# Will this change to a Trainium2 kernel pass its check?

The kernel runs 3 model parts in a row (granite350, mixerl, yuan) on the 8 cores of one Trainium2 chip. It is written with Tile and Bass and kept as a source tree under src/, which a build step joins into one file. The check builds it, runs it in the instruction-level simulator with the race detector on, and compares the outputs with a reference. The source before the change passes.

## The change

~~~diff
--- a/src/granite350/attention.py
+++ b/src/granite350/attention.py
@@ -9,10 +9,10 @@
 def run(S, nc, k):
     m, c, ar = k.g, k.consts, k.arena
     k.attn = st = State()
+    warm.keep(S, nc, k, 6, 8)
     for q, mark in enumerate(keys.turn(S, nc, k, 0, 4)):
         st.ready[q] = [mark]
     warm.keep(S, nc, k, 6, 6)
-    rotated = (S.pool, S.pool.mark(query.combine(nc.gpsimd, k, 1)))
     st.vx_ready = keys.values(S, nc, k)
     for t in scores.ORDER:
         scores.unit(S, nc, k, 0, t)
@@ -22,25 +22,30 @@
     for kv in range(4):
         units = [lambda t=t: scores.unit(S, nc, k, kv + 1, t) for t in scores.ORDER]
         if kv == 0:
-            between = units + nothing + [lambda: scores.rows(S, nc, k, 1)]
+            between = nothing + units + [lambda: (scores.rows(S, nc, k, 1), project(S, nc, k))]
         elif kv == 1:
-            between = [lambda: second(S, nc, k, rotated)] + units + [lambda: scores.rows(S, nc, k, 2)]
+            between = [lambda: turn(S, nc, k)] + units + [lambda: scores.rows(S, nc, k, 2)]
         elif kv == 2:
             between = units + nothing + [lambda: scores.rows(S, nc, k, 3)]
         else:
             between = nothing + [lambda: flip(S, nc, k, 0)] + 4 * nothing
         probs.head(S, nc, k, kv, between)
     nc.scalar.preload_act_table(ACT.Silu)
-    S.leave(S.pe, m.kall, m.kT, m.qT, m.mrow, m.vx, m.qr, m.mixN, c.ident, c.mask, c.maskT, c.zeros, *m.p)
+    S.leave(S.pe, m.hT, k.stream.tiles["w_q1"], m.kall, m.kT, m.qT, m.mrow, m.vx, m.qr, m.mixN, c.ident, c.mask, c.maskT, c.zeros, *m.p)
     S.leave(S.act, m.kT, m.qT, *m.p)
-    S.leave(S.dve, m.kT, m.qT, m.mrow, m.mixN, m.mixT, m.small)
+    S.leave(S.dve, m.kT, m.qT, m.mrow, m.mixN, m.mixT, m.small, m.rope_a, m.rope_b, k.cos, k.sin)
     S.leave(S.pool, m.qr, m.rope_a, m.rope_b)
-def second(S, nc, k, rotated):
+def project(S, nc, k):
+    st = k.attn
+    S.pe.wait(S.dve, st.max_done[6])
+    st.rotated = query.second(S, nc, k, 1)
+    st.bank1 = S.dve.n
+def turn(S, nc, k):
     st = k.attn
     S.pe.wait(S.dve, st.max_done[7])
     marks = keys.turn(S, nc, k, 1, 0)
-    marks += [query.turn(S, nc, k, kv, kv, rotated) for kv in (2, 3)]
-    st.ready[2] = st.ready[3] = marks
+    marks += [query.turn(S, nc, k, kv, kv, st.rotated) for kv in (2, 3)]
+    st.ready[2] = st.ready[3] = [*marks, (S.dve, st.bank1)]
 def flip(S, nc, k, kp):
     m, c, st = k.g, k.consts, k.attn
     S.pe.wait(S.dve, st.max_done[15])
--- a/src/granite350/mixout.py
+++ b/src/granite350/mixout.py
@@ -7,16 +7,16 @@
     m, c, ar, st = k.g, k.consts, k.arena, k.attn
     S.pe.wait(S.act, st.exp_done[19])
     done = []
-    for kp in range(2):
-        wo = k.stream.tiles[f"w_o{kp}"]
-        if kp:
+    for kp, n in ((0, 0), (1, None), (0, 1), (1, 0), (1, 1)):
+        if n is None:
             flip(S, nc, k, 1)
+            continue
         for mark in st.mix_ready[kp]:
             S.pe.wait(*mark)
-        for n in range(2):
-            for g in range(4):
-                last = nc.tensor.matmul(ar.bank(4 + n), lhsT=m.mixT[:, kp, g, :], rhs=wo[:, g, 512 * n : 512 * n + 512], start=kp + g == 0, stop=kp == 1 and g == 3)
-            done += [S.pe.mark(last)] * kp
+        wo = k.stream.tiles[f"w_o{kp}"]
+        for g in range(4):
+            last = nc.tensor.matmul(ar.bank(4 + n), lhsT=m.mixT[:, kp, g, :], rhs=wo[:, g, 512 * n : 512 * n + 512], start=kp + g == 0, stop=kp == 1 and g == 3)
+        done += [S.pe.mark(last)] * kp
     S.leave(S.pe, *[k.stream.tiles[f"w_o{n}"] for n in range(2)])
     rows, flips = [], []
     for n in range(2):
--- a/src/granite350/plan.py
+++ b/src/granite350/plan.py
@@ -46,8 +46,9 @@
     for q, n in enumerate(("w_k", "w_v")):
         kv.append((w[n].rearrange("(h p k) n -> p h (k n)", h=2, k=4), lambda t, q=q: t[:, q].rearrange("p (h k) n -> p h (k n)", h=2)))
     stream.add("wkv", [128, 2, 8, 256], kv)
-    for h in range(2):
-        stream.add(f"w_q{h}", [128, 4, 1024], [(rows("w_q", h), lambda t: t[:])])
+    for n in range(2):
+        parts = [(rows("w_q", h, slice(512 * n, 512 * n + 512)), lambda t, h=h: t[:, 4 * h : 4 * h + 4, :]) for h in range(2)]
+        stream.add(f"w_q{n}", [128, 8, 512], parts)
     wo = w["w_o"].rearrange("(kp kv g e) n -> kp kv e g n", kp=2, kv=2, g=4)
     for kp in range(2):
         stream.add(f"w_o{kp}", [128, 4, 1024], [(wo[kp, kv], lambda t, kv=kv: t[64 * kv : 64 * kv + 64]) for kv in range(2)])
--- a/src/granite350/query.py
+++ b/src/granite350/query.py
@@ -1,31 +1,28 @@
 from src.common import transpose, warm
+from src.common.matmul import accumulate
 from src.common.types import BF
 from src.granite350 import rope
-def project(S, nc, k):
+def first(S, nc, k):
     m, ar = k.g, k.arena
-    done = {}
-    for h in range(2):
-        wq = k.stream.tiles[f"w_q{h}"]
-        for i in range(4):
-            for n in range(2):
-                last = nc.tensor.matmul(ar.bank(n), lhsT=m.hT[:, 4 * h + i, :], rhs=wq[:, i, 512 * n : 512 * n + 512], start=h + i == 0, stop=h == 1 and i == 3)
-                if h == 1 and i == 3:
-                    done[n] = S.pe.mark(last)
-    warm.keep(S, nc, k, 5, 12)
-    S.dve.wait(S.pe, done[0])
-    S.dve.settle(products(nc, k, 0))
+    S.dve.wait(S.pe, project(S, nc, k, 0, 0))
+    warm.keep(S, nc, k, 5, 16)
+    S.dve.settle(products(nc, k, 0, 0))
     ready = (S.dve, S.dve.mark(combine(nc.vector, k, 0)))
     for kv in range(2):
         turn(S, nc, k, kv, 6 + kv, ready)
-    S.dve.wait(S.pe, done[1])
-    S.dve.mark(products(nc, k, 1))
-    k.consts.turn_rows(S, nc, ar.bank(4))
-    S.leave(S.pe, m.hT, m.qr, k.consts.ident, k.consts.zeros, ar.pairs[0], ar.pairs[2], ar.pairs[3], *[k.stream.tiles[f"w_q{n}"] for n in range(2)])
-    S.leave(S.dve, m.rope_a, m.rope_b, m.qr, m.qT, m.small, k.cos, k.sin, k.consts.cols, ar.pairs[0], ar.pairs[2], ar.pairs[3])
+    S.leave(S.pe, m.hT, m.qr, k.consts.ident, k.consts.zeros, ar.pairs[0], ar.pairs[2], ar.pairs[3], k.stream.tiles["w_q0"])
+    S.leave(S.dve, m.rope_a, m.rope_b, m.qr, m.qT, m.small, k.cos, k.sin, ar.pairs[0], ar.pairs[3])
     S.leave(S.act, m.qT, ar.pairs[3])
-def products(nc, k, n):
+def second(S, nc, k, bank):
+    S.dve.wait(S.pe, project(S, nc, k, 1, bank))
+    S.pool.wait(S.dve, S.dve.mark(products(nc, k, 1, bank)))
+    return S.pool, S.pool.mark(combine(nc.gpsimd, k, 1))
+def project(S, nc, k, n, bank):
+    wq = k.stream.tiles[f"w_q{n}"]
+    return accumulate(S, nc, k.arena.bank(bank), [(k.g.hT[:, i, :], wq[:, i, :]) for i in range(8)])
+def products(nc, k, n, bank):
     half = slice(512 * n, 512 * n + 512)
-    return rope.products(nc, k, k.arena.bank(n), k.g.rope_a[:, half], k.g.rope_b[:, half])
+    return rope.products(nc, k, k.arena.bank(bank), k.g.rope_a[:, half], k.g.rope_b[:, half])
 def combine(eng, k, n):
     half = slice(512 * n, 512 * n + 512)
     return rope.combine(eng, k.g.qr[:, half], k.g.rope_a[:, half], k.g.rope_b[:, half])
--- a/src/mixerl/channels.py
+++ b/src/mixerl/channels.py
@@ -6,11 +6,12 @@
 def norm(S, nc, k, tiles):
     m, c, ar = k.m, k.consts, k.arena
     stats = {j: m.small[:, 16 * j : 16 * j + 16] for j in tiles}
+    power = {}
     for j in tiles:
         S.pool.wait(S.dve, norms.mean_var(S, nc, m.x2full[:, :, j, :], stats[j]))
-    var = m.small[:, 16 * tiles[0] : 16 * tiles[-1] + 16].rearrange("p (j s) -> p j s", s=16)[:, :, 13]
-    S.dve.wait(S.pool, norms.rsqrt(S, nc, var, var, 1.0, C.EPS, c.half[:].broadcast_to((128, len(tiles)))))
+        power[j] = norms.rsqrt(S, nc, stats[j][:, 13:14], stats[j][:, 13:14], 1.0, C.EPS, c.half[:])
     for j in tiles:
+        S.dve.wait(S.pool, power[j])
         h = S.dve.mark(norms.apply(nc, m.hj[j][:].rearrange("p (c f) -> p c f", c=8), m.x2full[:, :, j, :], stats[j]))
         S.pe.wait(S.dve, h)
         out = ar.bank(NORM_BANKS[j]).bitcast(BF)
--- a/src/schedule.py
+++ b/src/schedule.py
@@ -57,23 +57,24 @@
         rows = (nc.sync, c.raw, k.sems["rows"], list(c.row_loads()))
         own = [(nc.sync, tile, k.sems[n], [(tile[:], src[:].unsqueeze(0).broadcast_to((128, 128)))]) for n, (tile, src) in k.rows.items()]
         cos, sin = (front.own_rows(k, n, t) for n, t in (("cos", k.cos), ("sin", k.sin)))
-        k.stream.batch(gains[0], front.own_rows(k, "x", g.x), "wkv", cos, sin, "w_q1", gains[1], rows, *own)
+        k.stream.batch(gains[0], front.own_rows(k, "x", g.x), "wkv", cos, sin, "w_q0")
         with k.beats.section("granite_front") as S:
             front.run(S, nc, k)
         ex.send(g.kall[:], g.kr[:], repeat="R (j i) f -> S (R i) j f", sizes={"i": 16})
         ex.send(g.vall[:], g.v[:], repeat="R (j i) f -> S (R i) j f", sizes={"i": 16})
         with k.beats.section("granite_query") as S:
-            query.project(S, nc, k)
-        k.stream.batch("y_in1", behind=(g.kall, g.vall))
+            query.first(S, nc, k)
+        k.stream.batch("w_q1", "w_o1", gains[1], rows, *own, "y_in1", behind=(g.kall, g.vall))
         with k.beats.section("granite_own") as S:
             attention.run(S, nc, k)
             mixout.run(S, nc, k)
             mlp.own(S, nc, k)
         ex.pair(g.xr[:], g.xo[:])
         k.stream.batch("y_in3")
-        fold(k, 0, 2, "pool")
         with k.beats.section("granite_other") as S:
             mlp.carry(k)
+            S.act.wait(S.dve, c.turn_rows(S, nc, k.arena.bank(3)))
+            yuan_fold.run(S, nc, k, (0, 1), S.pool, nc.gpsimd)
             mlp.hidden(S, nc, k, 1, lambda: yuan_fold.run(S, nc, k, (2, 3), S.dve, nc.vector))
             mlp.down(S, nc, k)
         ex.pair(g.got[:], g.part[:])
@@ -103,7 +104,7 @@
         with k.beats.section("mixer_second_up") as S:
             channels.second_up(S, nc, k)
         fold(k, 7, 8, "dve")
-        waiting(k, 6, 16)
+        waiting(k, 6, 40)
         with k.beats.section("mixer_output0") as S:
             output.run(S, nc, k, 0)
         ex.send(flat(m.y1[0]), m.y1o[0][:].rearrange("p j f -> p (j f)"), repeat="R p f -> S p R f")
~~~

## Review

Nothing has been printed yet beyond the change itself. The change splits w_q by columns, moves the second half of the query projection into attention, and moves turn_rows to granite_other. Which stages, streams and batches does src/schedule.py set up around these lines?

~~~text
$ cat -n src/schedule.py | sed -n '1,80p'
1	from contextlib import ExitStack
2	from types import SimpleNamespace
3	import concourse.bass as bass
4	from src.common.arena import CONST, RECV, Arena, Region
5	from src.common.consts import Consts
6	from src.common.exchange import Exchange
7	from src.common.section import Beats
8	from src.common.stream import Stream
9	from src.common import warm
10	from src.common.types import BF
11	from src.granite350 import attention, front, mixout, mlp, query
12	from src.granite350 import config as granite_config
13	from src.granite350 import plan as granite_plan
14	from src.mixerl import channels, hand, output, tokens
15	from src.mixerl import fold as mixer_fold
16	from src.mixerl import plan as mixer_plan
17	from src.yuan import fold as yuan_fold
18	from src.yuan import hidden
19	from src.yuan import norm as yuan_norm
20	from src.yuan import output as yuan_output
21	from src.yuan import plan as yuan_plan
22	def setup(tc, ins, stack):
23	    nc = tc.nc
24	    k = SimpleNamespace(nc=nc)
25	    k.arena = ar = Arena(nc, stack)
26	    k.w = {n.removeprefix("granite350_"): v for n, v in ins.items() if n.startswith("granite350_")}
27	    mw = {n.removeprefix("mixerl_"): v for n, v in ins.items() if n.startswith("mixerl_")}
28	    yw = {n.removeprefix("yuan_"): v for n, v in ins.items() if n.startswith("yuan_")}
29	    k.pid_sp, k.pid_pool = nc.sync.partition_id(), nc.gpsimd.partition_id()
30	    k.g, k.m, k.y = granite_plan.tensors(ar), mixer_plan.tensors(ar), yuan_plan.tensors(ar)
31	    region = Region(ar, CONST, RECV)
32	    k.consts = c = Consts(region, granite_config.BIG)
33	    k.cos, k.sin = region("cos", [128, 32], BF, 2), region("sin", [128, 32], BF, 2)
34	    k.g_t, k.b_t, k.b_dn = (region(n, [128, 128], BF, 2) for n in ("g_t", "b_t", "b_dn"))
35	    k.b_c16 = region("b_c16", [128, 8], BF, 2)
36	    k.rows = {"g_t": (k.g_t, mw["g_t0"]), "b_t": (k.b_t, mw["b_t0"]), "b_dn": (k.b_dn, mw["b_c0down"])}
37	    k.g_a, k.g_m = (c.gain(k.w[n], granite_plan.ORDER) for n in ("g_a", "g_m"))
38	    k.g_c, k.b_c = (c.gain(mw[n], "(p k) -> p k") for n in ("g_c0", "b_c0"))
39	    k.b_tu, k.b_td, k.b_up, k.g_y = (c.turned(v) for v in (mw["b_tu0"], mw["b_td0"], mw["b_c0up"], yw["g_m"]))
40	    k.ss1, k.r1, k.ss2, k.r2 = (k.g.small[:, i : i + 1] for i in range(4))
41	    k.stream = Stream(ar, tc)
42	    granite_plan.loads(k.stream, k.w)
43	    mixer_plan.loads(k.stream, mw)
44	    yuan_plan.loads(k.stream, yw)
45	    k.beats = Beats(tc)
46	    k.sems = {n: tc.alloc_semaphore(f"in_{n}") for n in ("x", "cos", "sin", "gains", "late", "rows", *k.rows)}
47	    return k
48	def run(tc, ins, outs):
49	    nc = tc.nc
50	    with ExitStack() as stack:
51	        k = setup(tc, ins, stack)
52	        g, m, y, c = k.g, k.m, k.y, k.consts
53	        buffers = [g.kall, g.vall, g.xr, g.got, m.xt, m.ht, m.x2full, *m.got, *m.y1, *y.got, y.y0, *y.y2]
54	        stack.enter_context(tc.manual_schedule())
55	        ex = Exchange(tc, stack, buffers, 16)
56	        gains = [(eng, c.gains[i], k.sems[n], list(c.gain_loads(2 * i, 2 * i + 2))) for i, (eng, n) in enumerate(((nc.scalar, "gains"), (nc.sync, "late")))]
57	        rows = (nc.sync, c.raw, k.sems["rows"], list(c.row_loads()))
58	        own = [(nc.sync, tile, k.sems[n], [(tile[:], src[:].unsqueeze(0).broadcast_to((128, 128)))]) for n, (tile, src) in k.rows.items()]
59	        cos, sin = (front.own_rows(k, n, t) for n, t in (("cos", k.cos), ("sin", k.sin)))
60	        k.stream.batch(gains[0], front.own_rows(k, "x", g.x), "wkv", cos, sin, "w_q1", gains[1], rows, *own)
61	        with k.beats.section("granite_front") as S:
62	            front.run(S, nc, k)
63	        ex.send(g.kall[:], g.kr[:], repeat="R (j i) f -> S (R i) j f", sizes={"i": 16})
64	        ex.send(g.vall[:], g.v[:], repeat="R (j i) f -> S (R i) j f", sizes={"i": 16})
65	        with k.beats.section("granite_query") as S:
66	            query.project(S, nc, k)
67	        k.stream.batch("y_in1", behind=(g.kall, g.vall))
68	        with k.beats.section("granite_own") as S:
69	            attention.run(S, nc, k)
70	            mixout.run(S, nc, k)
71	            mlp.own(S, nc, k)
72	        ex.pair(g.xr[:], g.xo[:])
73	        k.stream.batch("y_in3")
74	        fold(k, 0, 2, "pool")
75	        with k.beats.section("granite_other") as S:
76	            mlp.carry(k)
77	            mlp.hidden(S, nc, k, 1, lambda: yuan_fold.run(S, nc, k, (2, 3), S.dve, nc.vector))
78	            mlp.down(S, nc, k)
79	        ex.pair(g.got[:], g.part[:])
80	        k.stream.batch("y_in7")
~~~

schedule.py lines 60 to 74 show the batches by last tile name and the separate pool fold that the change merges into granite_other. How does the stream choose tiles, queues and slots for a batch, and what does behind do?

~~~text
$ cat -n src/common/stream.py | sed -n '1,80p'
1	from src.common.arena import SLOT, SLOTS
2	from src.common.types import BF
3	RINGS = 16
4	class Stream:
5	    def __init__(self, arena, tc):
6	        self.tc, self.nc, self.arena, self.n, self.batches = tc, tc.nc, arena, 0, 0
7	        self.sems = [tc.alloc_semaphore(f"ring{i}") for i in range(RINGS)]
8	        self.plan, self.tiles = [], {}
9	    def add(self, name, shape, parts):
10	        self.plan.append((name, shape, parts))
11	    def batch(self, *items, behind=()):
12	        self.batches += 1
13	        done = {}
14	        with self.tc.tile_critical(name=f"stream{self.batches}", done=done):
15	            if behind:
16	                self.nc.sync.keepalive_nop([self.nc.sync.lower_ap(b[:]) for b in behind])
17	            for item in items:
18	                for eng, tile, sem, copies in self._upto(item) if isinstance(item, str) else [item]:
19	                    for out, src in copies:
20	                        eng.dma_start(out=out, in_=src).then_inc(sem, 16)
21	                    done.setdefault((sem, 16 * len(copies)), []).extend([tile[:], *(b[:] for b in behind)])
22	                    behind = ()
23	    def _upto(self, last):
24	        name = None
25	        while name != last:
26	            name, shape, parts = self.plan[self.n]
27	            tile = self.tiles[name] = self.arena.place(name, shape, BF, SLOT * (self.n % SLOTS))
28	            yield self.nc.sync, tile, self.sems[self.n % RINGS], [(part(tile), src) for src, part in parts]
29	            self.n += 1
~~~

stream.py lines 11 to 29 show slots taken modulo SLOTS and behind attached to the first load of the batch, now w_q1. The sizes of SLOT, SLOTS and the banks are still unknown. Where does the arena put the slots, the banks and the other regions?

~~~text
$ cat -n src/common/arena.py | sed -n '1,80p'
1	from src.common.types import F32, U8
2	SLOT, SLOTS = 8192, 13
3	RING, CONST, RECV, WORK = 0, 106496, 110592, 163328
4	END = 212832
5	CELLS = dict(
6	    x=2048, y0=2048, hT=2048, rope_a=4096, rope_b=4096, kr=512, v=512, qr=2048, vx=4160, kT=8192, qT=4096, p=4096,
7	    mixT=2048, mixN=2048, small=512, small2=512, xs=2080, xo=2080, part=2048,
8	)
9	class Arena:
10	    def __init__(self, nc, stack):
11	        self.nc = nc
12	        self.base = -(-nc.sbuf_base // 32) * 32
13	        stack.enter_context(nc.sbuf_tensor("arena", [128, END], U8))
14	        at, self.cells = WORK, {}
15	        for name, size in CELLS.items():
16	            self.cells[name] = (at, at + size)
17	            at += size
18	        assert at <= END, at
19	        self.pairs = [nc.alloc_psum_tensor(f"pair{i}", [128, 1024], F32) for i in range(4)]
20	    def place(self, name, shape, dtype, offset):
21	        return self.nc.alloc_sbuf_tensor_at(name, list(shape), dtype, offset=self.base + offset)
22	    def cell(self, cell, name, shape, dtype, at=0, wide=False):
23	        a, b = self.cells[cell]
24	        size = 4 if dtype == F32 else 2
25	        for d in shape[1:]:
26	            size *= d
27	        assert wide or a + at + size <= b, (name, at, size)
28	        return self.place(name, shape, dtype, a + at)
29	    def bank(self, i):
30	        return self.pairs[i // 2][:, 512 * (i % 2) : 512 * (i % 2) + 512]
31	class Region:
32	    def __init__(self, arena, start, end):
33	        self.arena, self.at, self.end = arena, start, end
34	    def __call__(self, name, shape, dtype, size):
35	        n = size
36	        for d in shape[1:]:
37	            n *= d
38	        t = self.arena.place(name, shape, dtype, self.at)
39	        self.at += -(-n // 32) * 32
40	        assert self.at <= self.end, (name, self.at, self.end)
41	        return t
~~~

Stream._upto places each stream tile in the arena by its index, so the order of the stream.add calls matters. Which tiles does the granite plan add, and with what shapes?

~~~text
$ cat -n src/granite350/plan.py | sed -n '1,80p'
1	from types import SimpleNamespace
2	from src.common.arena import RECV
3	from src.common.types import BF, F32
4	ORDER = "(h p k) -> p h k"
5	def tensors(ar):
6	    def at(cell, name, shape, dtype=BF, at=0):
7	        return ar.cell(cell, "g_" + name, shape, dtype, at)
8	    return SimpleNamespace(
9	        x=at("x", "x", [128, 1024]),
10	        y0=at("y0", "y0", [128, 1024]),
11	        hT=at("hT", "hT", [128, 8, 128]),
12	        rope_a=at("rope_a", "rope_a", [128, 1024], F32),
13	        rope_b=at("rope_b", "rope_b", [128, 1024], F32),
14	        kr=at("kr", "kr", [128, 256]),
15	        v=at("v", "v", [128, 256]),
16	        qr=at("qr", "qr", [128, 1024]),
17	        vx=at("vx", "vx", [128, 8, 4, 65]),
18	        kT=at("kT", "kT", [128, 4, 8, 128]),
19	        qT=at("qT", "qT", [128, 4, 8, 4, 16]),
20	        p=[at("p", f"p{i}", [128, 512], at=1024 * i) for i in range(4)],
21	        mixT=at("mixT", "mixT", [128, 2, 4, 128]),
22	        mixN=at("mixN", "mixN", [128, 2, 4, 2, 64]),
23	        small=at("small", "small", [128, 64], F32),
24	        mrow=at("small", "mrow", [128, 16], at=256),
25	        junk0=at("mixT", "junk0", [128, 1024]),
26	        x1=at("rope_a", "x1", [128, 1024], F32),
27	        hidT=at("rope_b", "hidT", [128, 4, 4, 128]),
28	        x1b=at("qr", "x1b", [128, 1024]),
29	        xs=at("xs", "xs", [128, 1024]),
30	        xo=at("xo", "xo", [128, 1026]),
31	        sg=[at("p", f"sg{i}", [128, 512], F32, 2048 * i) for i in range(2)],
32	        hid=[at("mixN", f"hid{i}", [128, 512], at=1024 * i) for i in range(2)],
33	        junk=at("qT", "junk", [128, 1024]),
34	        part=at("part", "part", [128, 1024]),
35	        xr=ar.place("g_xr", [128, 1026], BF, RECV + 36352),
36	        got=ar.place("g_got", [128, 1024], BF, RECV + 36352 + 2080),
37	        kall=ar.place("g_kall", [128, 8, 256], BF, RECV),
38	        vall=ar.place("g_vall", [128, 8, 256], BF, RECV + 4096),
39	    )
40	def tile(x, t):
41	    return x.rearrange("p (h c k) -> p h k c", h=2, k=4)[:, t // 4, t % 4, :]
42	def loads(stream, w):
43	    def rows(name, h, cols=slice(0, 1024)):
44	        return w[name].rearrange("(h p k) n -> p h k n", h=2, k=4)[:, h, :, cols]
45	    kv = []
46	    for q, n in enumerate(("w_k", "w_v")):
47	        kv.append((w[n].rearrange("(h p k) n -> p h (k n)", h=2, k=4), lambda t, q=q: t[:, q].rearrange("p (h k) n -> p h (k n)", h=2)))
48	    stream.add("wkv", [128, 2, 8, 256], kv)
49	    for h in range(2):
50	        stream.add(f"w_q{h}", [128, 4, 1024], [(rows("w_q", h), lambda t: t[:])])
51	    wo = w["w_o"].rearrange("(kp kv g e) n -> kp kv e g n", kp=2, kv=2, g=4)
52	    for kp in range(2):
53	        stream.add(f"w_o{kp}", [128, 4, 1024], [(wo[kp, kv], lambda t, kv=kv: t[64 * kv : 64 * kv + 64]) for kv in range(2)])
54	    for name in ("w_gate", "w_up"):
55	        for h in range(2):
56	            stream.add(f"{name}{h}", [128, 4, 1024], [(rows(name, h), lambda t: t[:])])
57	    down = w["w_down"].rearrange("(f p k) n -> f p k n", f=2, k=4)
58	    for f in range(2):
59	        stream.add(f"w_down{f}", [128, 4, 1024], [(down[f], lambda t: t[:])])
~~~

The schedule moves gains[1], rows and the own rows behind the gathers and moves turn_rows to bank 3. What does Consts.turn_rows read, write and mark, and which tiles hold the results?

~~~text
$ cat -n src/common/consts.py | sed -n '1,80p'
1	import concourse.bass as bass
2	from src.common.types import ALU, BF, F32
3	class Consts:
4	    def __init__(self, region, big):
5	        self.big = big
6	        self.ident = region("ident", [128, 128], BF, 2)
7	        self.ident32 = region("ident32", [128, 128], F32, 4)
8	        self.tri = region("tri", [128, 128], BF, 2)
9	        self.maskT = region("maskT", [128, 2, 128], BF, 2)
10	        self.mask = region("mask", [128, 2, 128], BF, 2)
11	        self.half = region("half", [128, 1], F32, 4)
12	        self.zeros = region("zeros", [128, 256], BF, 2)
13	        self.raw = region("raw", [32, 128], BF, 2)
14	        self.gains = [region(f"gains{i}", [128, 16], BF, 2) for i in range(2)]
15	        self.cols = region("cols", [128, 64], F32, 4)
16	        self.gain_parts, self.row_parts = [], []
17	    def gain(self, src, order):
18	        i = len(self.gain_parts)
19	        self.gain_parts.append((self.gains[i // 2][:, 8 * (i % 2) : 8 * (i % 2) + 8], src.rearrange(order, p=128, k=8 if "h" not in order else 4)))
20	        return self.cols[:, 8 * i : 8 * i + 8]
21	    def turned(self, src):
22	        at, n = sum(b - a for a, b, _ in self.row_parts), src.shape[0] // 128
23	        self.row_parts.append((at, at + n, src))
24	        return self.cols[:, 32 + at : 32 + at + n]
25	    def gain_loads(self, a, b):
26	        for dst, src in self.gain_parts[a:b]:
27	            yield dst.rearrange("p (h k) -> p h k", h=2) if len(src.shape) == 3 else dst, src
28	    def row_loads(self):
29	        for a, b, src in self.row_parts:
30	            yield self.raw[a:b, :], src.rearrange("(k p) -> k p", p=128)
31	    def build(self, S, nc, pid):
32	        p, g, big = S.pool, nc.gpsimd, self.big
33	        p.settle(g.memset(self.ident[:], 0.0))
34	        ident = p.mark(g.affine_select(out=self.ident[:], in_=self.ident[:], compare_op=ALU.not_equal, fill=1.0, base=0, pattern=[[-1, 128]], channel_multiplier=1))
35	        g.memset(self.half[:], -0.5)
36	        g.memset(self.maskT[:, 0, :], 0.0)
37	        p.settle(g.memset(self.tri[:], 0.0))
38	        g.memset(self.maskT[:, 1, :], big)
39	        p.settle(g.affine_select(out=self.tri[:], in_=self.tri[:], compare_op=ALU.is_ge, fill=big, base=0, pattern=[[1, 128]], channel_multiplier=-1))
40	        own = self.tri[:, bass.ds(pid * 16, 16)].unsqueeze(1).broadcast_to((128, 4, 16))
41	        for b in range(2):
42	            mask = g.tensor_copy(self.maskT[:, b, 64 * b : 64 * b + 64].rearrange("p (g i) -> p g i", g=4), own)
43	        return ident, p.settle(mask)
44	    def turn_masks(self, S, nc, bank, mask):
45	        out = bank.bitcast(BF)[:, 0:256]
46	        S.pe.wait(S.pool, mask)
47	        for b in range(2):
48	            last = nc.tensor.transpose(out[:, 128 * b : 128 * b + 128], self.maskT[:, b, :], self.ident[:])
49	        S.dve.wait(S.pe, S.pe.mark(last))
50	        return S.dve.mark(nc.vector.tensor_copy(self.mask[:].rearrange("p b t -> p (b t)"), out))
51	    def turn_rows(self, S, nc, bank):
52	        n = self.row_parts[-1][1]
53	        out = bank.bitcast(BF)[:, 0:n]
54	        S.dve.wait(S.pe, S.pe.mark(nc.tensor.transpose(out, self.raw[0:n, :], self.ident[0:n, 0:n])))
55	        nc.vector.tensor_copy(self.cols[:, 16:32], self.gains[1][:])
56	        done = S.dve.settle(nc.vector.tensor_copy(self.cols[:, 32 : 32 + n], out))
57	        S.leave(S.pe, self.raw)
58	        S.leave(S.dve, self.gains[1])
59	        return done
~~~

The diff calls scores.unit and scores.rows around the new project and turn. Which banks do these use, and which marks do they wait on and set?

~~~text
$ cat -n src/granite350/scores.py | sed -n '1,70p'
1	from src.common.types import ALU, AX
2	ORDER = (3, 2, 1, 0)
3	def unit(S, nc, k, kv, t):
4	    m, c, st = k.g, k.consts, k.attn
5	    u, turn = 4 * kv + t, 4 * kv + ORDER.index(t)
6	    pair, n = k.arena.pairs[turn % 2], 256 * (t + 1)
7	    S.pe.wait(S.dve, st.max_done.get(turn - 2, 0))
8	    for mark in st.ready[kv]:
9	        S.pe.wait(*mark)
10	    lhsT = m.qT[:, kv, 2 * t : 2 * t + 2].rearrange("p j g i -> p (j g i)")
11	    keys = m.kT[:, kv].rearrange("p b t -> p (b t)")
12	    for a in range(0, n, 512):
13	        b = min(a + 512, n)
14	        nc.tensor.matmul(pair[:, a:b], lhsT=lhsT, rhs=keys[:, a:b], start=True, stop=b < n)
15	    diag = pair[:, 256 * t : n]
16	    last = nc.tensor.matmul(diag, lhsT=c.ident[:], rhs=c.mask[:].rearrange("p b t -> p (b t)"), start=False, stop=True)
17	    S.dve.wait(S.pe, S.pe.mark(last))
18	    inst = nc.vector.tensor_reduce(m.mrow[:, u : u + 1], pair[:, 0:n], axis=AX.X, op=ALU.max, negate=True)
19	    st.max_done[turn] = S.dve.mark(inst)
20	def rows(S, nc, k, kv):
21	    m, c, st = k.g, k.consts, k.attn
22	    out = k.arena.bank(6 + kv % 2)[0:1, :]
23	    S.pe.wait(*st.bank_free.get(kv, (S.dve, 0)))
24	    S.pe.wait(S.dve, st.max_done[4 * kv + 3])
25	    for t in range(4):
26	        u = 4 * kv + t
27	        last = nc.tensor.matmul(out[:, 128 * t : 128 * t + 128], lhsT=m.mrow[:, u : u + 1], rhs=c.ident[:], start=True, stop=True)
28	    S.act.wait(S.pe, S.pe.mark(last))
29	    st.rows_done[kv] = S.act.mark(nc.scalar.copy(m.qT[64:65, kv].rearrange("p j g i -> p (j g i)"), out))
~~~

In scores.py lines 3 to 19, bank 1 is last used by turn 4 before project, and in the diff ready[2] carries bank1. Open hazards are slot reuse of w_q1 by y_in1, cols readers after turn_rows, and bank 3. Which plan entries does a search for stream.add show?

~~~text
$ grep -rnE 'stream\.add|stream\.batch|def loads' src
src/schedule.py:60:        k.stream.batch(gains[0], front.own_rows(k, "x", g.x), "wkv", cos, sin, "w_q1", gains[1], rows, *own)
src/schedule.py:67:        k.stream.batch("y_in1", behind=(g.kall, g.vall))
src/schedule.py:73:        k.stream.batch("y_in3")
src/schedule.py:80:        k.stream.batch("y_in7")
src/schedule.py:99:        k.stream.batch("y_down2", behind=(m.x2full,))
src/granite350/plan.py:42:def loads(stream, w):
src/granite350/plan.py:48:    stream.add("wkv", [128, 2, 8, 256], kv)
src/granite350/plan.py:50:        stream.add(f"w_q{h}", [128, 4, 1024], [(rows("w_q", h), lambda t: t[:])])
src/granite350/plan.py:53:        stream.add(f"w_o{kp}", [128, 4, 1024], [(wo[kp, kv], lambda t, kv=kv: t[64 * kv : 64 * kv + 64]) for kv in range(2)])
src/granite350/plan.py:56:            stream.add(f"{name}{h}", [128, 4, 1024], [(rows(name, h), lambda t: t[:])])
src/granite350/plan.py:59:        stream.add(f"w_down{f}", [128, 4, 1024], [(down[f], lambda t: t[:])])
src/mixerl/plan.py:27:def loads(stream, w):
src/mixerl/plan.py:32:    stream.add("m_tok", [128, 3072], tok)
src/mixerl/plan.py:33:    stream.add("m_up", [128, 8, 512], [(w["w_c0up"].rearrange("(p k) n -> p k n", p=128), lambda t: t[:])])
src/mixerl/plan.py:34:    stream.add("m_down", [128, 4, 1024], [(w["w_c0down"].rearrange("(k p) n -> p k n", p=128), lambda t: t[:])])
src/yuan/plan.py:27:def loads(stream, w):
src/yuan/plan.py:34:        stream.add(f"y_in{i}", [128, 4, C.OWN], parts)
src/yuan/plan.py:40:        stream.add(f"y_down{i}", [128, 2, C.DIM], parts)
~~~

The diff runs yuan_fold inside granite_other on the Pool line after turn_rows, whose last copy the Vector line settles and for which the diff makes the Scalar line wait. Which engines of yuan_fold read the cols columns, and what orders them?

~~~text
$ cat -n src/yuan/fold.py | sed -n '1,50p'
1	from src.common.types import ACT, ALU
2	def run(S, nc, k, blocks, line, eng):
3	    for i in blocks:
4	        w = k.stream.tiles[f"y_in{i}"]
5	        second = w[:, 2:4, :].rearrange("p a n -> p (a n)")
6	        first = w[:, 0:2, :].rearrange("p a n -> p (a n)")
7	        last = nc.scalar.activation(second, second, ACT.Copy, scale=k.g_y[:, 8 + i : 9 + i])
8	        if line is S.pool:
9	            last = nc.scalar.activation(first, first, ACT.Copy, scale=k.g_y[:, i : i + 1])
10	        line.wait(S.act, S.act.mark(last))
11	        if line is S.pool:
12	            line.mark(eng.tensor_tensor(first, first, second, op=ALU.add))
13	        else:
14	            line.mark(eng.scalar_tensor_tensor(first, first, k.g_y[:, i : i + 1], second, op0=ALU.mult, op1=ALU.add))
15	        S.leave(S.act, w, k.consts.cols)
16	        S.leave(line, w)
17	        if line is S.dve:
18	            S.leave(line, k.consts.cols)
~~~

yuan/fold.py lines 7 to 11 show that Scalar reads g_y on the Pool line. The main open hazard is w_q1 at slot 2. How many tiles does the mixer plan add before the y_in tiles?

~~~text
$ cat -n src/mixerl/plan.py | sed -n '18,40p'
18	        y1o=[at("kr", "y1o0", [128, 2, 128]), at("v", "y1o1", [128, 1, 128])],
19	        small=at("small2", "small", [128, 64], F32),
20	        b_up=at("small2", "b_up", [128, 4], F32, 256),
21	        xt=recv(8192, "xt", [128, 3, 128]),
22	        ht=recv(8960, "ht", [128, 3, 128]),
23	        x2full=recv(9728, "x2full", [128, 8, 3, 128]),
24	        got=[recv(15872, "got0", [128, 8, 2, 128]), recv(19968, "got1", [128, 8, 1, 128])],
25	        y1=[recv(22016, "y1a", [128, 8, 2, 128]), recv(26112, "y1b", [128, 8, 1, 128])],
26	    )
27	def loads(stream, w):
28	    tok = [
29	        (w["w_tu0"].rearrange("(k p) n -> p k n", p=128), lambda t: t[:, 0:1536].rearrange("p (k n) -> p k n", k=3)),
30	        (w["w_td0"].rearrange("(k p) n -> p k n", p=128), lambda t: t[:, 1536:3072].rearrange("p (k n) -> p k n", k=4)),
31	    ]
32	    stream.add("m_tok", [128, 3072], tok)
33	    stream.add("m_up", [128, 8, 512], [(w["w_c0up"].rearrange("(p k) n -> p k n", p=128), lambda t: t[:])])
34	    stream.add("m_down", [128, 4, 1024], [(w["w_c0down"].rearrange("(k p) n -> p k n", p=128), lambda t: t[:])])
~~~

The place of y_in1 in the stream decides whether it reuses the slot of w_q1 in the same batch. In which order does the yuan plan add its y_in and y_down tiles, and how large are they?

~~~text
$ cat -n src/yuan/plan.py | sed -n '1,45p'
1	from types import SimpleNamespace
2	from src.common.arena import RECV
3	from src.common.types import BF, F32
4	from src.yuan import config as C
5	def tensors(ar):
6	    def at(cell, name, shape, dtype=BF, at=0):
7	        return ar.cell(cell, "y_" + name, shape, dtype, at)
8	    def recv(at, name, shape):
9	        return ar.place("y_" + name, shape, BF, RECV + at)
10	    return SimpleNamespace(
11	        yT=at("rope_b", "yT", [128, 8, 256]),
12	        rt=at("qr", "rt", [128, 2, 128], F32),
13	        rb=at("qr", "rb", [128, 256], F32, 1024),
14	        junk=[at("xs", "junk0", [128, 1024]), at("xo", "junk1", [128, 1024])],
15	        hid=at("vx", "hid", [128, 6, 256]),
16	        tg=[at("mixT", f"tg{i}", [128, 256], F32, 1024 * i) for i in range(2)],
17	        tu=[at("mixN", f"tu{i}", [128, 256], F32, 1024 * i) for i in range(2)],
18	        sg=[at("x", f"sg{i}", [128, 256], F32, 1024 * i) for i in range(2)],
19	        part=[at("kT", f"part{i}", [128, 2048], at=4096 * i) for i in range(2)],
20	        res=at("hT", "res", [128, 2, 256]),
21	        out=[at("kr", "out0", [128, 256]), at("v", "out1", [128, 256])],
22	        small=at("small", "small", [128, 8], F32),
23	        got=[recv(28160 + 4096 * i, f"got{i}", [128, 8, 256]) for i in range(2)],
24	        y0=recv(36352, "y0all", [128, 8, 1024]),
25	        y2=[recv(4096 * i, f"y2all{i}", [128, 8, 256]) for i in range(2)],
26	    )
27	def loads(stream, w):
28	    for i in range(8):
29	        parts = []
30	        for half in range(2):
31	            for q, name in enumerate(("w_gate", "w_up")):
32	                row = C.HALF * half + 128 * i
33	                parts.append((w[name][row : row + 128, :], lambda t, n=2 * half + q: t[:, n, :]))
34	        stream.add(f"y_in{i}", [128, 4, C.OWN], parts)
35	    for i in range(3):
36	        parts = []
37	        for q in range(2):
38	            a, n = C.HID[2 * i + q]
39	            parts.append((w["w_down"][a : a + n, :], lambda t, q=q, n=n: t[0:n, q, :]))
40	        stream.add(f"y_down{i}", [128, 2, C.DIM], parts)
~~~

mixerl/plan.py lines 32 to 34 and yuan/plan.py lines 28 to 34 give y_in1 index 11 granite tiles plus 3 mixer tiles plus 1 = 15, and 15 modulo 13 is slot 2, that of w_q1. What do the docs pages say about stale or overlapping placed tensors inside a critical section?

~~~text
$ grep -rnE 'tile_critical|alloc_sbuf_tensor_at|another tensor|stale' docs
(library or docs, not printed)
~~~

The search pointed to docs/trainium-docs/programming-models/02-tile.md lines 118 to 160, where Tile puts no waits between one instruction of a critical body and another and, with done=, keeps accesses to aliases placed under different names in order at the edges. It also pointed to 05-dma-engines.md line 425: on a single queue of a single SDMA engine, transfers begin in sequence, yet an earlier one may still be writing when a later one has completed. What does the Tile page say about two body writes to aliased bytes with done entries?

~~~text
$ cat -n docs/trainium-docs/programming-models/02-tile.md | sed -n '116,170p'
(library or docs, not printed)
~~~

02-tile.md lines 118 and 166 to 169 say that Tile puts no waits between a body's own instructions and leaves their order to the kernel. Slot 2 is decided by printed lines: w_q1 and y_in1 share it in one batch with no wait between.

## Verdict

1. The change moves the load of w_q1 from the first batch to the second and its use into attention.run, inside granite_own.
2. stream.py line 27 places tile n at SLOT * (n % SLOTS); arena.py line 2 gives 13 slots. granite350/plan.py lines 46 to 59 add 11 tiles (w_q1 is index 2), mixerl/plan.py lines 32 to 34 add 3, yuan/plan.py line 34 then gives y_in1 index 15. 15 % 13 = 2, the slot of w_q1.
3. Before, granite_query read w_q1 and query.project left it before y_in1 was loaded. Now both transfers stand in one tile_critical on nc.sync (stream.py lines 14 to 21) with different semaphores and no wait between them. Tile adds none within a body, and one queue does not order completed writes. The PE reads w_q1 only afterwards. This fires: likely reported as a data race of two writes; the later read would be of y_in1's bytes.
4. Banks: scores.py lines 6 to 19 close bank 1, through max_done[6], then ready[2] with bank1.
5. turn_rows: S.act.wait orders Scalar, which reads g_y in fold.py lines 7 and 9; the Pool line does not read it. Closed for granite_other's pool fold.
6. Open: bank 3 in granite_other against the earlier users, and where turn_rows' cols are left on DVE, since consts.py lines 51 to 59 leave only raw and gains[1]; both weigh less.

Forecast: data race.

## The check

~~~text
tile_stack_granite350_mixerl_yuan.py: 37 modules, 1280 lines
E   concourse.bass_interp.WorkerRaceCondition: Worker process crashed during simulation: 1 (exit code 1), 2 (exit code 1), 3 (exit code 1), 4 (exit code 1), 5 (exit code 1), 6 (exit code 1), 7 (exit code 1), 8 (exit code 1)
E   Worker 1 raised bass_rust.RaceCondition: Single-core race (core 0)
E   WRITE(timed_kernel/y_in1_420) without proper synchronization with prior op WRITE(timed_kernel/w_q1_378) that updates ring2 to 16, but this WRITE only waited on ring2 >= 0. Both are SDMA packets (numbered per (queue, engine) ring, over the whole run, in the order their producers registered them): prior is packets on HWDGE queue of SP (qSPDynamicHW) engines 0,1,2,3,4,5,6,7,8,9,10,11,12,13,14,15 (#7 on engine 0); current is packets on HWDGE queue of SP (qSPDynamicHW) engines 0,1,2,3,4,5,6,7,8,9,10,11,12,13,14,15 (#36 on engine 0): same ring (engine 0), but no packet from #7 up to (not including) #36 carries DMB or WB, and a bit on the later packet itself orders nothing before it. Remedy: DMB or WB on the earlier packet (or one between them) if the producer can set it, else wait the earlier DMA's semaphore before issuing the later one.
E   Prior Instruction I-379 :  SP DMACopy wait:S[DMAHOSTGEN0_88]>=16 out=[dt.bfloat16@timed_kernel/w_q1_378_set:[[4096, 128], [512, 4], [1, 512]]] in=[dt.bfloat16@granite350_w_q_set+512:[[1024, 512], [1, 1], [1, 512]]] queue=qSPDynamicHW mode=Copy oob_is_err=True cce_op=AluOpType.bypass single_packet=False ant_dge_precooked=False  update:S[ring2]+=16 layer=timed_kernel
E   Current Instruction I-421 :  SP DMACopy out=[dt.bfloat16@timed_kernel/y_in1_420_set:[[2752, 128], [1, 688]]] in=[dt.bfloat16@yuan_w_gate_set+88064:[[688, 128], [1, 688]]] queue=qSPDynamicHW mode=Copy oob_is_err=True cce_op=AluOpType.bypass single_packet=False ant_dge_precooked=True  update:S[ring15]+=16 layer=timed_kernel
E   Prior WRITE AP: PhysicalAccessPattern(ap=[[4096, 128], [512, 4], [1, 512]], offset=0, dtype=dt.bfloat16, dynamic_ap_info=None, memref='timed_kernel/w_q1_378', memsetref='timed_kernel/w_q1_378_set', shape_register=None, bass_ap=None)
E   Current WRITE AP: PhysicalAccessPattern(ap=[[2752, 128], [1, 688]], offset=0, dtype=dt.bfloat16, dynamic_ap_info=None, memref='timed_kernel/y_in1_420', memsetref='timed_kernel/y_in1_420_set', shape_register=None, bass_ap=None)
E   Shadow view of prior WRITE:170
E   Shadow view of current WRITE:299
E   Prior Instruction Traceback:
E     File "test_sim_stack_granite350_mixerl_yuan.py", line 1161, in test_tile_stack_granite350_mixerl_yuan
E       _rtest()
E     File "test_sim_stack_granite350_mixerl_yuan.py", line 867, in test_tile_stack_granite350_mixerl_yuan
E       _ret = tile_stack_granite350_mixerl_yuan_kernel(tc, ins, outs)
E     File "src/main.py:11, in tile_stack_granite350_mixerl_yuan_kernel
E       schedule__run(tc, ins, outs)
E     File "src/schedule.py:67, in schedule__run
E       k.stream.batch("w_q1", "w_o1", gains[1], rows, *own, "y_in1", behind=(g.kall, g.vall))
E     File "src/common/stream.py:20, in batch
E       eng.dma_start(out=out, in_=src).then_inc(sem, 16)
E   Current Instruction Traceback:
E     File "test_sim_stack_granite350_mixerl_yuan.py", line 1161, in test_tile_stack_granite350_mixerl_yuan
E       _rtest()
E     File "test_sim_stack_granite350_mixerl_yuan.py", line 867, in test_tile_stack_granite350_mixerl_yuan
E       _ret = tile_stack_granite350_mixerl_yuan_kernel(tc, ins, outs)
E     File "src/main.py:11, in tile_stack_granite350_mixerl_yuan_kernel
E       schedule__run(tc, ins, outs)
E     File "src/schedule.py:67, in schedule__run
E       k.stream.batch("w_q1", "w_o1", gains[1], rows, *own, "y_in1", behind=(g.kall, g.vall))
E     File "src/common/stream.py:20, in batch
E       eng.dma_start(out=out, in_=src).then_inc(sem, 16)
E   caused by RuntimeError: in instruction I-421: OpDebugInfo(OpDebugInfoData { op_name: None, tensorizer_id: None, filename: Some("tile_stack_granite350_mixerl_yuan.py"), lineno: Some(202), bass_funcname: Some("common_stream__Stream.batch"), kernel_name: Some("test_tile_stack_granite350_mixerl_yuan:timed_kernel"), 
E   (The other workers' errors are in this exception's `raised`, and on stderr.)
1 failed
~~~

## Finding the cause

The run answered that the check reports a data race: y_in1 is written over w_q1 with no wait in one batch. One repair is to load y_in1 after granite_own. Which marks and leaves do the lines after mlp.down give for banks, ident and cols in granite_other?

~~~text
$ cat -n src/granite350/mlp.py | sed -n '71,125p'
71	def down(S, nc, k):
72	    m, ar = k.g, k.arena
73	    S.pe.wait(S.act, k.silu_done[3])
74	    own = _down(S, nc, k, 0, 0)
75	    flip(S, nc, k, 2)
76	    flip(S, nc, k, 3)
77	    S.dve.wait(S.pe, own)
78	    S.dve.mark(nc.vector.scalar_tensor_tensor(m.x1[:, 0:512], ar.bank(4), C.RESIDUAL, m.x1[:, 0:512], op0=ALU.mult, op1=ALU.add))
79	    for n, line in enumerate((S.act, S.dve)):
80	        half = slice(512 * n, 512 * n + 512)
81	        line.wait(S.pe, _down(S, nc, k, 1, n))
82	        if line is S.act:
83	            S.act.mark(nc.scalar.activation(m.part[:, half], ar.bank(6 + n), ACT.Copy, scale=C.RESIDUAL))
84	        else:
85	            S.dve.mark(nc.vector.tensor_scalar(m.part[:, half], ar.bank(6 + n), C.RESIDUAL, None, op0=ALU.mult))
86	    S.leave(S.pe, m.xr, m.hidT, *m.hid, k.consts.ident, *[k.stream.tiles[f"w_down{h}"] for h in range(2)], *ar.pairs)
87	    S.leave(S.dve, m.xr, m.x1, m.hidT, m.part, *m.hid, *m.sg, *ar.pairs)
88	    S.leave(S.act, m.xr, m.hidT, m.part, *m.sg, *ar.pairs)
89	def rest(S, nc, k):
90	    m, ar = k.g, k.arena
91	    k.hidT_ready = {f: (S.act, 0) for f in range(4)}
92	    S.dve.wait(S.pe, _down(S, nc, k, 0, 1))
93	    S.dve.mark(nc.vector.scalar_tensor_tensor(m.x1[:, 512:1024], ar.bank(5), C.RESIDUAL, m.x1[:, 512:1024], op0=ALU.mult, op1=ALU.add))
94	    S.leave(S.pe, m.hidT, *[k.stream.tiles[f"w_down{h}"] for h in range(2)], ar.pairs[2])
95	    S.leave(S.dve, m.x1, ar.pairs[2])
96	def output(S, nc, k):
97	    m = k.g
98	    for n in range(2):
99	        half = slice(512 * n, 512 * n + 512)
100	        last = nc.vector.tensor_tensor(m.y0[:, half], m.got[:, half], m.x1[:, half], op=ALU.add)
101	    S.dve.settle(last)
102	    S.leave(S.dve, m.y0, m.got, m.x1)
~~~

A batch for y_in1 can stand before or after ex.pair. Which engine and waits does ex.pair put ahead of the later loads on nc.sync?

~~~text
$ cat -n src/common/exchange.py | sed -n '1,80p'
1	from concourse import mybir
2	from concourse.replica_groups import get_cc_xor_peer_info
3	from src.common.types import ALL, I32
4	class Exchange:
5	    def __init__(self, tc, stack, buffers, count):
6	        self.tc, self.k = tc, 0
7	        self.cc = stack.enter_context(tc.collective(replica_groups=ALL, shared_outs=[b[:] for b in buffers], sems=count))
8	    def send(self, out, src, **pattern):
9	        sem = self._next()
10	        inc = self.cc.remote_dma_broadcast_einops(out, src, remote_sem=sem, **pattern)
11	        self.cc.wait_inc(sem, inc, acquire=[out])
12	    def pair(self, out, src):
13	        sem = self._next()
14	        for arm in self.tc.SwitchCoreId([mybir.EngineType.Pool], n=128):
15	            peer = get_cc_xor_peer_info(arm.logical % 128, 1)
16	            self.cc.remote_dma(out.bitcast(I32), src.bitcast(I32), remote_sem=sem, pid=peer.peer_pid, routing_id=peer.peer_routing_id, dma_engine_mask=peer.peer_dma_mask)
17	        self.cc.wait_inc(sem, bin(peer.peer_dma_mask).count("1"), acquire=[out])
18	    def gather(self, out, src):
19	        sem = self._next()
20	        for arm in self.tc.SwitchCoreId([mybir.EngineType.Pool], n=128):
21	            core = arm.logical % 128
22	            rank = core % 8
23	            if rank:
24	                peer = get_cc_xor_peer_info(core, rank)
25	                self.cc.remote_dma(out[:, rank, :], src, remote_sem=sem, pid=peer.peer_pid, routing_id=peer.peer_routing_id, dma_engine_mask=peer.peer_dma_mask)
26	            else:
27	                masks = [get_cc_xor_peer_info(core + r, r).peer_dma_mask for r in range(1, 8)]
28	                self.cc.wait_inc(sem, sum(bin(m).count("1") for m in masks), acquire=[out])
29	    def _next(self):
30	        self.k += 1
31	        return self.cc.sems[self.k - 1]
~~~

attention.run now runs rope.products on Vector and rope.combine on Pool for the second half inside its own section. How many instructions do products and combine issue, and do they depend on each other inside one engine?

~~~text
$ grep -rnE '^.*$' src/granite350/rope.py
1:from src.common.types import ALU
2:def products(nc, k, psum, a, b):
3:    n = psum.shape[1] // 32
4:    v = psum.rearrange("p (h e) -> p h e", e=32)
5:    for out, table in ((a, k.cos), (b, k.sin)):
6:        last = nc.vector.scalar_tensor_tensor(
7:            out.rearrange("p (h e) -> p h e", e=32), v, k.r1, table[:].unsqueeze(1).broadcast_to((128, n, 32)), op0=ALU.mult, op1=ALU.mult
8:        )
9:    return last
10:def combine(eng, out, a, b):
11:    o, a, b = (t.rearrange("p (h two e) -> p h two e", two=2, e=32) for t in (out, a, b))
12:    eng.tensor_sub(o[:, :, 0, :], a[:, :, 0, :], b[:, :, 1, :])
13:    return eng.tensor_add(o[:, :, 1, :], a[:, :, 1, :], b[:, :, 0, :])
~~~

The schedule in src/ now holds the changed lines, and the patch must copy whole lines from it. What are the exact batch, pair and granite_other lines after the change?

~~~text
$ cat -n src/schedule.py | sed -n '58,84p'
58	        own = [(nc.sync, tile, k.sems[n], [(tile[:], src[:].unsqueeze(0).broadcast_to((128, 128)))]) for n, (tile, src) in k.rows.items()]
59	        cos, sin = (front.own_rows(k, n, t) for n, t in (("cos", k.cos), ("sin", k.sin)))
60	        k.stream.batch(gains[0], front.own_rows(k, "x", g.x), "wkv", cos, sin, "w_q0")
61	        with k.beats.section("granite_front") as S:
62	            front.run(S, nc, k)
63	        ex.send(g.kall[:], g.kr[:], repeat="R (j i) f -> S (R i) j f", sizes={"i": 16})
64	        ex.send(g.vall[:], g.v[:], repeat="R (j i) f -> S (R i) j f", sizes={"i": 16})
65	        with k.beats.section("granite_query") as S:
66	            query.first(S, nc, k)
67	        k.stream.batch("w_q1", "w_o1", gains[1], rows, *own, "y_in1", behind=(g.kall, g.vall))
68	        with k.beats.section("granite_own") as S:
69	            attention.run(S, nc, k)
70	            mixout.run(S, nc, k)
71	            mlp.own(S, nc, k)
72	        ex.pair(g.xr[:], g.xo[:])
73	        k.stream.batch("y_in3")
74	        with k.beats.section("granite_other") as S:
75	            mlp.carry(k)
76	            S.act.wait(S.dve, c.turn_rows(S, nc, k.arena.bank(3)))
77	            yuan_fold.run(S, nc, k, (0, 1), S.pool, nc.gpsimd)
78	            mlp.hidden(S, nc, k, 1, lambda: yuan_fold.run(S, nc, k, (2, 3), S.dve, nc.vector))
79	            mlp.down(S, nc, k)
80	        ex.pair(g.got[:], g.part[:])
81	        k.stream.batch("y_in7")
82	        with k.beats.section("granite_rest") as S:
83	            mlp.rest(S, nc, k)
84	        with k.beats.section("granite_output") as S:
~~~

The last lines showed that mlp.down leaves ident and the pairs, ex.pair switches on Pool, rope.products is two Vector instructions read by Pool after one mark, and line 67 still ends at y_in1 while line 73 follows granite_own. Does stopping the early batch at y_in0 let the check go through?

The message names a write of y_in1 (I-421) with no synchronisation after the write of w_q1 (I-379), both from the same stream.batch on line 67 of src/schedule.py. stream.py line 27 places tile n at slot n % 13; w_q1 is tile 2 and y_in1 is tile 15 (11 granite tiles, 3 mixer tiles, y_in0 at 14), so both lie in slot 2. stream.py lines 14 to 21 issue a batch as one tile_critical, between whose own instructions Tile puts no waits. Before the change w_q1 was loaded in the first batch and read in granite_query, both ahead of that batch. The change moved its load into line 67 and its use into attention.run, but left y_in1 as the end of the same batch. Even a wait between the transfers would let y_in1 replace w_q1 before its use.

~~~diff
--- a/src/schedule.py
+++ b/src/schedule.py
@@ -64,7 +64,7 @@
         ex.send(g.vall[:], g.v[:], repeat="R (j i) f -> S (R i) j f", sizes={"i": 16})
         with k.beats.section("granite_query") as S:
             query.first(S, nc, k)
-        k.stream.batch("w_q1", "w_o1", gains[1], rows, *own, "y_in1", behind=(g.kall, g.vall))
+        k.stream.batch("w_q1", "w_o1", gains[1], rows, *own, "y_in0", behind=(g.kall, g.vall))
         with k.beats.section("granite_own") as S:
             attention.run(S, nc, k)
             mixout.run(S, nc, k)
~~~

The check likely passes. The y_in3 batch on line 73 then loads y_in1, y_in2 and y_in3 after granite_own, where S.leave lists w_q1 for PE, so Tile orders the load of y_in1 behind the last read of w_q1. The fold of blocks 0 and 1 comes after that batch.

~~~text
tile_stack_granite350_mixerl_yuan.py: 37 modules, 1280 lines
Relative error of output 0 in the simulator: 1.540e-03
Relative error of output 1 in the simulator: 3.783e-03
Relative error of output 2 in the simulator: 4.907e-03
1 passed
~~~

## Why

In src/common/stream.py, line 27 places tile n at slot n % 13. The plans make w_q1 tile 2 and y_in1 tile 15, so both lie in slot 2. The change moved the load of w_q1 into the batch on line 67 of src/schedule.py, which already ended at y_in1. Both loads then stood on nc.sync in one tile_critical, in which stream.py issues no wait for the ring semaphore of w_q1. The first run raised RaceCondition: the write of y_in1 waited only on ring2 >= 0. The one edit ended that batch at y_in0, which left y_in1 to the batch on line 73, after granite_own, and the check passed. In these runs, y_in1 in the same batch as w_q1 failed, while y_in1 in a batch after the section that reads w_q1 held.

Read before the verdict: src/schedule.py:1-80, src/common/stream.py:1-80, src/common/arena.py:1-80, src/granite350/plan.py:1-80, src/common/consts.py:1-80, src/granite350/scores.py:1-70, src/yuan/fold.py:1-50, src/mixerl/plan.py:18-40, src/yuan/plan.py:1-45, docs/trainium-docs/programming-models/02-tile.md:116-170.
